# Will this change to a Trainium2 kernel pass its check?

The kernel runs 3 model parts in a row (pythia1b, helium, granmoe) on the 8 cores of one Trainium2 chip. It is written with Tile and Bass and kept as a source tree under src/, which a build step joins into one file. The check builds it, runs it in the instruction-level simulator with the race detector on, and compares the outputs with a reference. The source before the change passes.

## The change

~~~diff
--- a/src/granmoe/plan.py
+++ b/src/granmoe/plan.py
@@ -11,7 +11,7 @@
         self.angles = a("hid", 1024, "g_angles", [P, 2, 32], BF, (0, 2))
         self.w_o = a("mlp", 36864, "g_w_o", [P, 2, 1024], BF, (7, 9))
         self.keys = [a("hm", 3072 * j, f"g_keys{j}", [P, 24, 64], BF, (7, 8)) for j in range(3)]
-        self.v = [a("att", 5376 + 3072 * j, f"g_v{j}", [P, 24, 64], BF, (5, 9)) for j in range(3)]
+        self.v = [a("early", 40960 + 3072 * j, f"g_v{j}", [P, 24, 64], BF, (8, 9)) for j in range(3)]
         self.kt = a("early", 0, "g_kt", [P, PAIRS, KEYS], BF, (8, 9))
         self.y1 = a("early", 14336, "g_y1", [P, K, ROWS], BF, (9, 10))
         self.sq = a("early", 14720, "g_sq", [P, K, ROWS], BF, (9, 9))
--- a/src/helium/plan.py
+++ b/src/helium/plan.py
@@ -14,8 +14,7 @@
         self.h = [a("part", 6144 + 3072 * j, f"h{j}", [P, 8, ROWS], BF, (7, 7)) for j in range(2)]
         self.hid = [a("hid", 384 * f, f"h_hid{f}", [P, ROWS], BF, (7, 8)) for f in range(len(FF))]
         self.part = a("part", 6144, "h_part", [P, 16, ROWS], BF, (8, 9))
-        self.recv = a("early", 8192, "h_recv", [P, 8, 2, ROWS], BF, (9, 10))
-        self.recv_dram = k.nc.dram_tensor("h_recv_dram", [P, 8, 2, ROWS], BF)
+        self.recv = a("att", 5376, "h_recv", [P, 8, 2, ROWS], BF, (5, 10))
         self.last = a("small", 11520, "last_part", [P, 8, 24], BF, (8, 9))
         self.last_recv = a("small", 0, "last_recv", [P, 8, 8, 24], BF, (0, 9))
         self.own = [a("small", 7680 + 384 * j, f"h_own{j}", [P, ROWS], BF, (9, 10)) for j in range(2)]
--- a/src/schedule.py
+++ b/src/schedule.py
@@ -16,8 +16,8 @@
     k = Kernel(tc, ins, outs)
     setup.place(k)
     k.py, k.he, k.gr = PythiaPlan(k), HeliumPlan(k), GranmoePlan(k)
-    targets = [*k.py.recv[LATE], *k.py.recv[EARLY], *k.py.y, k.he.last_recv, k.gr.recv, k.he.all_rows, k.py.all_rows[EARLY]]
-    drams = [k.he.recv_dram[:, :, :, :], k.py.all_rows[LATE][:, :, :, :]]
+    targets = [*k.py.recv[LATE], *k.py.recv[EARLY], *k.py.y, k.he.last_recv, k.he.recv, k.gr.recv, k.he.all_rows, k.py.all_rows[EARLY]]
+    drams = [k.py.all_rows[LATE][:, :, :, :]]
     with tc.manual_schedule():
         k.x = Exchange(k, [t[:] for t in targets] + drams, 14)
         first_rows(k)
@@ -95,7 +95,7 @@
     with Section(k) as s:
         helium_down.tiles(k, s, range(8, 16))
         output.zeros(k, s)
-    k.x.send(k.he.recv_dram[:, :, :, :], k.he.part[:], rearrange="R p (S a) t -> S p R a t")
+    k.x.send(k.he.recv[:], k.he.part[:], rearrange="R p (S a) t -> S p R a t")
 def granmoe(k):
     p = k.py
     k.x.send_home(p.all_rows[LATE][:, :, :, :], p.rows[LATE][:])
@@ -103,8 +103,6 @@
         down.tiles(k, s, EARLY, EVEN)
     k.x.scatter_parts(p.recv[EARLY][0][:], p.part[EARLY][0][:])
     with Section(k) as s:
-        mark = k.stream.load(s, k.he.recv, k.he.recv[:], k.he.recv_dram[:, :, :, :])
-        s.frees(mark, k.he.recv_dram)
         keys.pairs(k, s, range(12))
         down.tiles(k, s, EARLY, ODD[:3])
         h, squared = granmoe_norm.rows(k, s)
~~~

## Review

The change moves g_v from region att to region early and h_recv from region early into region att at byte 5376, and the send goes there without the DRAM tensor h_recv_dram. This look asks how src/schedule.py orders the sections and sends around those tiles.

~~~text
$ cat -n src/schedule.py | sed -n '1,80p'
1	from src.common import rows, setup
2	from src.common.exchange import Exchange
3	from src.common.kernel import Kernel
4	from src.common.names import ACT
5	from src.common.order import Section, wait
6	from src.granmoe import keys, load as granmoe_load, mix as granmoe_mix, norm as granmoe_norm, output, project as granmoe_project
7	from src.granmoe import rotation, scores as granmoe_scores
8	from src.granmoe.plan import Plan as GranmoePlan
9	from src.helium import down as helium_down, fold as helium_fold, gate, load as helium_load, norm as helium_norm
10	from src.helium.plan import Plan as HeliumPlan
11	from src.pythia1b import down, fold, load, mix, norm, project, scores, tables, up
12	from src.pythia1b.config import EARLY, LATE
13	from src.pythia1b.plan import Plan as PythiaPlan
14	EVEN, ODD = range(0, 16, 2), range(1, 16, 2)
15	def run(tc, ins, outs):
16	    k = Kernel(tc, ins, outs)
17	    setup.place(k)
18	    k.py, k.he, k.gr = PythiaPlan(k), HeliumPlan(k), GranmoePlan(k)
19	    targets = [*k.py.recv[LATE], *k.py.recv[EARLY], *k.py.y, k.he.last_recv, k.gr.recv, k.he.all_rows, k.py.all_rows[EARLY]]
20	    drams = [k.he.recv_dram[:, :, :, :], k.py.all_rows[LATE][:, :, :, :]]
21	    with tc.manual_schedule():
22	        k.x = Exchange(k, [t[:] for t in targets] + drams, 14)
23	        first_rows(k)
24	        attention_and_late_rows(k)
25	        late_exchange(k)
26	        helium(k)
27	        granmoe(k)
28	        ends(k)
29	        k.x.close()
30	    k.arena.close()
31	def first_rows(k):
32	    weights = load.weights(k)
33	    setup.early(k)
34	    with Section(k) as s:
35	        load.rows(k, s)
36	        k.stream.batch(s, k.small[0], k.vectors[0].loads(), k.nc.scalar)
37	        k.stream.batch(s, k.small[1], k.vectors[1].loads() + load.angles(k) + granmoe_load.angles(k), k.nc.sync)
38	        k.stream.run(s, weights)
39	        norm.emit(k, s)
40	    load.residual(k)
41	    project.emit(k)
42	    rotation.emit(k)
43	def attention_and_late_rows(k):
44	    p = k.py
45	    with Section(k) as s:
46	        k.stream.run(s, helium_load.gate_up(k, 0))
47	        scores.emit(k, s)
48	        up.tiles(k, s, LATE, (0, 1, 2))
49	        mix.turn(k, s, LATE)
50	        up.tiles(k, s, LATE, (3,))
51	        mix.values(k, s, LATE)
52	        up.tiles(k, s, LATE, (4,))
53	        mix.turn(k, s, EARLY)
54	        up.tiles(k, s, LATE, (5,))
55	        mix.values(k, s, EARLY)
56	        up.tiles(k, s, LATE, (6, 7))
57	        s.frees(k.mark["scores"], p.q, p.k)
58	    with Section(k) as s:
59	        tables.residual(k, s)
60	    for j, which in enumerate((EVEN, ODD)):
61	        with Section(k) as s:
62	            down.tiles(k, s, LATE, which)
63	        k.x.scatter_parts(p.recv[LATE][j][:], p.part[LATE][j][:])
64	def late_exchange(k):
65	    p = k.py
66	    with Section(k) as s:
67	        up.tiles(k, s, EARLY, (0, 1, 2))
68	        fold.tile(k, s, LATE, 0)
69	    k.x.gather_tiles(p.y[0][:], p.own[LATE][0][:])
70	    with Section(k) as s:
71	        fold.tile(k, s, LATE, 1)
72	    k.x.gather_tiles(p.y[1][:], p.own[LATE][1][:])
73	    with Section(k) as s:
74	        up.tiles(k, s, EARLY, (3, 4))
75	        wait(k.nc.sync, k.mark["hid", EARLY, 4])
76	        k.stream.run(s, helium_load.gate_up(k, 1))
77	        up.tiles(k, s, EARLY, (5, 6, 7))
78	        rows.turn(k, s, p.own[LATE], p.rows[LATE])
79	        k.nc.scalar.preload_act_table(ACT.Sqrt)
80	def helium(k):
~~~

The result showed the section order up to late_exchange: tiles p.y[0] and p.y[1] receive one gather_tiles each there, and p.recv[LATE][0] and p.recv[LATE][1] one scatter each before. This look asks what stands in helium, granmoe and ends around the send of h_part and the g_v writes.

~~~text
$ cat -n src/schedule.py | sed -n '80,150p'
80	def helium(k):
81	    with Section(k) as s:
82	        gains = helium_norm.gains(k, s)
83	        gate.emit(k, s, gains, helium_norm.squares(k, s), range(4))
84	    with Section(k) as s:
85	        gate.emit(k, s, None, None, range(4, 7))
86	        keys.pad(k, s)
87	        k.stream.run(s, helium_load.down(k))
88	        k.stream.run(s, granmoe_load.cache(k, "k"))
89	        k.stream.run(s, granmoe_load.projections(k))
90	        k.stream.run(s, granmoe_load.cache(k, "v"))
91	        k.stream.run(s, granmoe_load.output(k))
92	    with Section(k) as s:
93	        helium_down.tiles(k, s, range(8))
94	    k.x.send(k.he.last_recv[:], k.he.last[:], repeat="R p d t -> S p R d t")
95	    with Section(k) as s:
96	        helium_down.tiles(k, s, range(8, 16))
97	        output.zeros(k, s)
98	    k.x.send(k.he.recv_dram[:, :, :, :], k.he.part[:], rearrange="R p (S a) t -> S p R a t")
99	def granmoe(k):
100	    p = k.py
101	    k.x.send_home(p.all_rows[LATE][:, :, :, :], p.rows[LATE][:])
102	    with Section(k) as s:
103	        down.tiles(k, s, EARLY, EVEN)
104	    k.x.scatter_parts(p.recv[EARLY][0][:], p.part[EARLY][0][:])
105	    with Section(k) as s:
106	        mark = k.stream.load(s, k.he.recv, k.he.recv[:], k.he.recv_dram[:, :, :, :])
107	        s.frees(mark, k.he.recv_dram)
108	        keys.pairs(k, s, range(12))
109	        down.tiles(k, s, EARLY, ODD[:3])
110	        h, squared = granmoe_norm.rows(k, s)
111	        down.tiles(k, s, EARLY, ODD[3:4])
112	        root = granmoe_norm.root(k, s, squared)
113	        there = granmoe_project.emit(k, s, h, root)
114	        down.tiles(k, s, EARLY, ODD[4:5])
115	        new = granmoe_project.turn(k, s, there)
116	        down.tiles(k, s, EARLY, ODD[5:6])
117	        there = granmoe_scores.emit(k, s)
118	        down.tiles(k, s, EARLY, ODD[6:8])
119	    k.x.scatter_parts(p.recv[EARLY][1][:], p.part[EARLY][1][:])
120	    with Section(k) as s:
121	        there = granmoe_mix.turn(k, s, there)
122	        there = granmoe_mix.values(k, s, there, new)
123	        output.project(k, s, there)
124	    k.x.send(k.gr.recv[:], k.gr.part[:], repeat="R p n -> S p R n")
125	    with Section(k) as s:
126	        marks = [helium_fold.tile(k, s, j) for j in range(2)]
127	        rows.turn(k, s, k.he.own, k.he.rows, *marks)
128	    k.x.send_home(k.he.all_rows[:], k.he.rows[:])
129	    rows.store(k, p.rows[LATE], p.all_rows[LATE][:, :, :, :], k.outs[0], 192)
130	def ends(k):
131	    p = k.py
132	    with Section(k) as s:
133	        fold.tile(k, s, EARLY, 0)
134	    with Section(k) as s:
135	        there = fold.tile(k, s, EARLY, 1)
136	        rows.turn(k, s, p.own[EARLY], p.rows[EARLY], there)
137	    k.x.send_home(p.all_rows[EARLY][:], p.rows[EARLY][:])
138	    with Section(k) as s:
139	        output.finish(k, s)
140	    k.nc.scalar.dma_start(out=k.outs[2][:, :], in_=k.gr.rows[:])
141	    rows.store(k, k.he.rows, k.he.all_rows[:], k.outs[1], 0)
142	    rows.store(k, p.rows[EARLY], p.all_rows[EARLY][:], k.outs[0], 0)
~~~

The schedule lines gave the order of sections, not byte ranges. This look asks which tiles src/helium/plan.py places in early and att, with which offsets, sizes and phase intervals.

~~~text
$ cat -n src/helium/plan.py | sed -n '1,50p'
1	from src.common.names import BF, F32, P
2	from src.helium.config import FF, K, PARTS, ROWS
3	class Plan:
4	    def __init__(self, k):
5	        a = k.arena.place
6	        self.w_gate = [a("early", at, f"w_gate{i}", [P, K, PARTS[i][1]], BF, (3, 7)) for i, at in enumerate((0, 32768))]
7	        self.w_up = [a("early", at, f"h_w_up{i}", [P, K, PARTS[i][1]], BF, (3, 7)) for i, at in enumerate((16384, 44544))]
8	        self.w_down = [a("mlp", 8192 * (1 + i), f"h_w_down{i}", [P, 2, 2048], BF, (7, 8)) for i in range(3)]
9	        self.w_down.append(a("mlp", 32768, "h_w_down3", [P, 1, 2048], BF, (7, 8)))
10	        self.g = [a("early", 56320 + 768 * i, f"g{i}", [P, ROWS], F32, (7, 7)) for i in range(2)]
11	        self.u = [a("early", 57856 + 768 * i, f"u{i}", [P, ROWS], F32, (7, 7)) for i in range(2)]
12	        self.root = a("early", 59392, "root", [P, ROWS], F32, (7, 7))
13	        self.sq = [a("hm", 9216 + 1536 * i, f"sq{i}", [P, 4, ROWS], BF, (7, 7)) for i in range(2)]
14	        self.h = [a("part", 6144 + 3072 * j, f"h{j}", [P, 8, ROWS], BF, (7, 7)) for j in range(2)]
15	        self.hid = [a("hid", 384 * f, f"h_hid{f}", [P, ROWS], BF, (7, 8)) for f in range(len(FF))]
16	        self.part = a("part", 6144, "h_part", [P, 16, ROWS], BF, (8, 9))
17	        self.recv = a("early", 8192, "h_recv", [P, 8, 2, ROWS], BF, (9, 10))
18	        self.recv_dram = k.nc.dram_tensor("h_recv_dram", [P, 8, 2, ROWS], BF)
19	        self.last = a("small", 11520, "last_part", [P, 8, 24], BF, (8, 9))
20	        self.last_recv = a("small", 0, "last_recv", [P, 8, 8, 24], BF, (0, 9))
21	        self.own = [a("small", 7680 + 384 * j, f"h_own{j}", [P, ROWS], BF, (9, 10)) for j in range(2)]
22	        self.rows = a("small", 10496, "h_rows", [96, 2, 256], BF, (9, 10))
23	        self.all_rows = a("early", 24576, "h_all_rows", [96, 8, 2, 256], BF, (9, 10))
~~~

The schedule lines gave the calls on k.x, not their waits. This look asks how src/common/exchange.py orders a send: what the sender waits for, and what the receivers do before data lands.

~~~text
$ cat -n src/common/exchange.py | sed -n '1,80p'
1	from concourse.replica_groups import get_cc_xor_peer_info
2	from src.common.names import CORES, ENG
3	ALL = [list(range(CORES))]
4	ARMS = 128
5	class Exchange:
6	    def __init__(self, k, targets, slots):
7	        self.k = k
8	        self.guard = k.tc.collective(replica_groups=ALL, shared_outs=targets, sems=slots)
9	        self.cc = self.guard.__enter__()
10	        self.slot = 0
11	    def close(self):
12	        self.guard.__exit__(None, None, None)
13	    def send(self, dst, src, **pattern):
14	        sem = self.cc.sems[self.slot]
15	        self.slot += 1
16	        inc = self.cc.remote_dma_broadcast_einops(dst, src, remote_sem=sem, **pattern)
17	        self.cc.wait_inc(sem, inc, acquire=[dst])
18	    def scatter_parts(self, dst, src):
19	        self.send(dst, src, rearrange="R p S t -> S p R t")
20	    def gather_tiles(self, dst, src):
21	        self.send(dst, src, repeat="R p t -> S p R t")
22	    def send_home(self, dst, src):
23	        sem = self.cc.sems[self.slot]
24	        self.slot += 1
25	        for arm in self.k.tc.SwitchCoreId([ENG.Pool], n=ARMS):
26	            rank = arm.logical % CORES
27	            if rank:
28	                peer = get_cc_xor_peer_info(arm.logical, rank)
29	                self.cc.remote_dma(dst[:, rank], src, remote_sem=sem, pid=peer.peer_pid, routing_id=peer.peer_routing_id, dma_engine_mask=peer.peer_dma_mask)
30	            else:
31	                masks = (get_cc_xor_peer_info(arm.logical + r, r).peer_dma_mask for r in range(1, CORES))
32	                self.cc.wait_inc(sem, sum(mask.bit_count() for mask in masks), acquire=[dst])
33	    def at_home(self, engine):
34	        for arm in self.k.tc.SwitchCoreId([engine], n=ARMS):
35	            if arm.logical % CORES == 0:
36	                yield
~~~

The helium plan gave: in early, w_gate1 at 32768 and h_w_up1 at 44544 stand near the new g_v at 40960. The source of the arena and of the stream has not been printed yet. Which files does src/ contain?

~~~text
$ wc -l src/*
    1 src/NAME
  206 src/build.py
   38 src/common/arena.py
   20 src/common/banks.py
   13 src/common/constants.py
   29 src/common/evacuate.py
   36 src/common/exchange.py
    3 src/common/fold.py
   22 src/common/kernel.py
    8 src/common/matmul.py
    9 src/common/names.py
   52 src/common/order.py
   15 src/common/rms.py
   17 src/common/rows.py
   27 src/common/setup.py
   15 src/common/softmax.py
   24 src/common/stream.py
    7 src/common/transpose.py
   36 src/common/vectors.py
    7 src/granmoe/config.py
   21 src/granmoe/keys.py
   19 src/granmoe/load.py
   33 src/granmoe/mix.py
   34 src/granmoe/norm.py
   32 src/granmoe/output.py
   30 src/granmoe/plan.py
   46 src/granmoe/project.py
   17 src/granmoe/rotation.py
   11 src/granmoe/scores.py
    5 src/helium/config.py
   21 src/helium/down.py
   12 src/helium/fold.py
   37 src/helium/gate.py
   15 src/helium/load.py
   26 src/helium/norm.py
   23 src/helium/plan.py
   15 src/main.py
   12 src/pythia1b/config.py
   19 src/pythia1b/down.py
   11 src/pythia1b/fold.py
   25 src/pythia1b/load.py
   32 src/pythia1b/mix.py
   65 src/pythia1b/norm.py
   39 src/pythia1b/plan.py
   64 src/pythia1b/project.py
   14 src/pythia1b/rotary.py
   24 src/pythia1b/scores.py
   24 src/pythia1b/tables.py
   17 src/pythia1b/up.py
  142 src/schedule.py
 1470 total
~~~

The result named src/common/arena.py, src/common/stream.py and src/common/order.py. This look asks how the arena orders tiles that share bytes and what the phase pair does.

~~~text
$ cat -n src/common/arena.py | sed -n '1,38p'
1	from concourse import mybir
2	from src.common.names import BF, F32
3	REGIONS = {
4	    "const": 2816,
5	    "late": 12288,
6	    "small": 12288,
7	    "mlp": 73728,
8	    "early": 61440,
9	    "hm": 12288,
10	    "att": 14592,
11	    "hid": 6144,
12	    "part": 12288,
13	    "tail": 4864,
14	}
15	class Arena:
16	    def __init__(self, nc):
17	        self.nc = nc
18	        self.base, at = (nc.sbuf_base + 31) // 32 * 32, 0
19	        self.guard = nc.sbuf_tensor("arena", [128, sum(REGIONS.values())], mybir.dt.uint8)
20	        self.guard.__enter__()
21	        self.start = {}
22	        for name, size in REGIONS.items():
23	            self.start[name] = at
24	            at += size
25	        self.placed = []
26	    def close(self):
27	        self.guard.__exit__(None, None, None)
28	    def place(self, region, at, name, shape, dtype, phases):
29	        size = {BF: 2, F32: 4}[dtype]
30	        for n in shape[1:]:
31	            size *= n
32	        assert at % 32 == 0 and at + size <= REGIONS[region], (name, at, size, REGIONS[region])
33	        lo = self.start[region] + at
34	        for other, a, b, life in self.placed:
35	            if lo < b and a < lo + size:
36	                assert phases[0] > life[1] or life[0] > phases[1], f"{name} {phases} meets {other} {life}"
37	        self.placed.append((name, lo, lo + size, phases))
38	        return self.nc.alloc_sbuf_tensor_at(name, shape, dtype, offset=self.base + lo)
~~~

The arena lines in the file list were counted at 38, and the stream file at 24. This look asks which engine queues a streamed load and what wait or release it carries.

~~~text
$ cat -n src/common/stream.py | sed -n '1,24p'
1	from src.common.order import Count, wait
2	LANES = 8
3	class Stream:
4	    def __init__(self, k):
5	        self.nc = k.nc
6	        self.lanes = [Count(k.tc, f"lane{i}") for i in range(LANES)]
7	        self.last = [None] * LANES
8	        self.turn = 0
9	    def load(self, s, tensor, dst, src, queue=None):
10	        i = self.turn % LANES
11	        self.turn += 1
12	        queue = queue or self.nc.sync
13	        wait(queue, self.last[i])
14	        self.last[i] = self.lanes[i].up(queue.dma_start(out=dst, in_=src), by=16)
15	        s.frees(self.last[i], tensor)
16	        return self.last[i]
17	    def batch(self, s, count, loads, queue):
18	        for _, dst, src in loads:
19	            mark = count.up(queue.dma_start(out=dst, in_=src), by=16)
20	        s.frees(mark, *(tensor for tensor, _, _ in loads))
21	        return mark
22	    def run(self, s, loads):
23	        for tensor, dst, src in loads:
24	            self.load(s, tensor, dst, src)
~~~

The list of files showed src/common/order.py with 52 lines, and Section and wait come from it. This look asks what a Section does with marks, what frees does, and how wait works.

~~~text
$ cat -n src/common/order.py | sed -n '1,52p'
1	class Count:
2	    def __init__(self, tc, name):
3	        self.name, self.sem = name, tc.alloc_semaphore(name)
4	        self.n = 0
5	        self.entry = 0
6	        self.seen = {}
7	    def up(self, inst, after=None, by=1):
8	        if after is not None and after[1] > after[0].entry:
9	            inst.wait_op(after[0].sem, after[1] - after[0].entry, "sem-ge")
10	        inst.then_inc(self.sem, by)
11	        self.n += by
12	        return self, self.n
13	def wait(engine, *marks):
14	    for mark in marks:
15	        if mark is None:
16	            continue
17	        count, value = mark
18	        if value > count.entry and value > count.seen.get(engine, 0):
19	            engine.wait_ge(count.sem, value - count.entry)
20	            count.seen[engine] = value
21	class Section:
22	    def __init__(self, k):
23	        self.k, self.done, self.last, self.constants = k, {}, {}, {}
24	    def __enter__(self):
25	        for count in self.k.counts:
26	            count.entry = count.n
27	            count.seen = {}
28	        self.guard = self.k.tc.tile_critical(done=self.done)
29	        self.guard.__enter__()
30	        self.banks = {}
31	        self.k.section = self
32	        return self
33	    def frees(self, mark, *tensors):
34	        count, value = mark
35	        assert value > count.entry, "a mark from before this section"
36	        for t in tensors:
37	            before = self.last.get((t.name, count.name))
38	            self.last[t.name, count.name] = (count, max(value, before[1] if before else 0), t)
39	    def __exit__(self, *exc):
40	        if exc[0] is None:
41	            for bank in self.banks.values():
42	                if bank.free is not None and bank.free[1] > bank.free[0].entry:
43	                    self.frees(bank.free, bank.tensor)
44	            for count, value, t in self.last.values():
45	                self.done.setdefault((count.sem, value - count.entry), []).append(t[:])
46	            for count in self.k.counts:
47	                if count.n > count.entry:
48	                    self.done.setdefault((count.sem, count.n - count.entry), [])
49	            if self.done:
50	                self.done[next(iter(self.done))].extend(t[:] for t in self.constants.values())
51	            self.k.section = None
52	        return self.guard.__exit__(*exc)
~~~

The list of files showed src/helium/gate.py with 37 lines, and the weights w_gate1 and h_w_up1 stand in the bytes of the new g_v. This look asks where the reads of those weights end and what they free.

~~~text
$ cat -n src/helium/gate.py | sed -n '1,37p'
1	from src.common.names import ACT, ALU, P
2	from src.common.order import wait
3	from src.helium.config import FF, K, ROWS
4	def half(k, s, bank, w, f, at, marks=None):
5	    nc, p, n = k.nc, k.he, FF[f]
6	    wait(nc.tensor, bank.free)
7	    order = [2 * r + j for j in range(2) for r in range(8)]
8	    for i, c in enumerate(order):
9	        wait(nc.tensor, marks and marks[i])
10	        inst = nc.tensor.matmul(bank.f[0:n, at:at + ROWS], lhsT=w[f // 4][:, c, f % 4 * P:f % 4 * P + n], rhs=p.h[c % 2][:, c // 2, :], start=i == 0, stop=i == K - 1)
11	    return k.pe.up(inst)
12	def finish(k, s, bank, f, up, root):
13	    nc, p, n = k.nc, k.he, FF[f]
14	    g, u = p.g[f % 2], p.u[f % 2]
15	    wait(nc.vector, up, root, k.mark.get(("g", f % 2)))
16	    a = k.dve.up(nc.vector.tensor_tensor(out=g[0:n], in0=bank.f[0:n, 0:ROWS], in1=p.root[0:n], op=ALU.mult))
17	    wait(nc.scalar, a)
18	    b = k.act.up(nc.scalar.activation(out=g[0:n], in_=g[0:n], func=ACT.Silu))
19	    bank.free = k.dve.up(nc.vector.tensor_tensor(out=u[0:n], in0=bank.f[0:n, ROWS:2 * ROWS], in1=p.root[0:n], op=ALU.mult))
20	    wait(nc.vector, b, bank.free)
21	    there = k.dve.up(nc.vector.tensor_tensor(out=p.hid[f][0:n], in0=g[0:n], in1=u[0:n], op=ALU.mult))
22	    k.mark["g", f % 2] = there
23	    s.frees(there, p.hid[f], g, u, p.root)
24	    s.frees(b, g)
25	def emit(k, s, gains, squares, which):
26	    p = k.he
27	    for f in which:
28	        bank = k.banks.next(s)
29	        half(k, s, bank, p.w_gate, f, 0, gains if f == 0 else None)
30	        if f == 0:
31	            next(squares), next(squares)
32	        up = half(k, s, bank, p.w_up, f, ROWS)
33	        if f == 0:
34	            next(squares), next(squares)
35	            k.mark["root"] = next(squares)
36	        finish(k, s, bank, f, up, k.mark["root"])
37	    s.frees(up, p.w_gate[f // 4], p.w_up[f // 4], *p.h)
~~~

The arena checks phase pairs at placement; Stream.load waits just for its own lane; Section marks releases at its end. Schedule lines 85 and 90 put the gate reads and the g_v loads in one section, so a wait on sync matters. Which lines of src/ wait on sync or use it?

~~~text
$ grep -rnE 'nc\.sync|wait\(queue|wait\(k\.nc' src
src/schedule.py:37:        k.stream.batch(s, k.small[1], k.vectors[1].loads() + load.angles(k) + granmoe_load.angles(k), k.nc.sync)
src/schedule.py:75:        wait(k.nc.sync, k.mark["hid", EARLY, 4])
src/common/evacuate.py:27:    wait(k.nc.vector, ready)
src/common/stream.py:12:        queue = queue or self.nc.sync
src/common/stream.py:13:        wait(queue, self.last[i])
src/common/rows.py:15:        k.nc.sync.dma_start(out=out[:, 0:256].rearrange("(t p) f -> p t f", p=Q), in_=rows[:])
src/common/rows.py:17:            k.nc.sync.dma_start(out=out[Q * t:Q * t + Q, 256:].rearrange("p (r f) -> p r f", f=256), in_=others[:, 1:8, t])
src/pythia1b/norm.py:5:    wait(k.nc.vector, k.mark["x", i])
src/pythia1b/norm.py:39:    wait(k.nc.tensor, bank.free)
src/pythia1b/project.py:36:        wait(k.nc.vector, there)
src/pythia1b/project.py:37:        wait(k.nc.scalar, there)
src/pythia1b/project.py:40:        wait(k.nc.vector, there)
src/pythia1b/project.py:41:        wait(k.nc.scalar, there)
src/pythia1b/project.py:46:        wait(k.nc.vector, tables.angles(k, s))
src/granmoe/project.py:28:    wait(nc.sync, vbank.free)
~~~

The bytes at risk are 40960 to 50176 of early, and h_w_up1 starts among them at 44544. Which pages of docs/ describe tile_critical or overlapping tensors?

~~~text
$ grep -rnE 'race detector|tile_critical|overlap.*(tensor|tile|address)|happens-before|stale|now another' docs
(library or docs, not printed)
~~~

The grep pointed to docs/trainium-docs/programming-models/02-tile.md lines 118 to 154: the body of a tile_critical section is raw code, and Tile adds no waits among its own instructions. This look asks what the rules after line 140 say about aliases.

~~~text
$ cat -n docs/trainium-docs/programming-models/02-tile.md | sed -n '116,178p'
(library or docs, not printed)
~~~

02-tile.md line 118 says that Tile adds no waits among the instructions of a tile_critical body. The g_v loads stand in the section of the gate reads, and no printed wait joins them. Does the check report that pair, and under which name?

## Verdict

1. The change moves g_v to early 40960 to 50176 (3 x 3072) and sends h_recv straight to att at 5376, without the DRAM copy.
2. Hazard A, g_v against helium weights. w_gate1 starts at early 32768, and h_w_up1 starts at 44544, in the bytes of g_v. gate.py line 10 reads them on PE for f 4 to 6 (schedule line 85). Line 90 loads g_v in the same section, on sync.
3. 02-tile.md says that Tile adds no waits among the instructions of a body, so none between aliases there either. Stream.load (line 13) waits for its own lane; helium and granmoe load.py add no wait on sync. The arena compares phases (7 before 8) and adds no wait. Hazard A should fire.
4. Hazard B, fold without the copy's mark: exchange.py line 17 acquires dst, which gives the reads their wait. Hazard B is likely closed.
5. Hazard A weighs most: the unordered PE read and DMA write should be reported as a data race. A bad read remains possible if the load lands first.

Forecast: data race.

## The check

~~~text
tile_stack_pythia1b_helium_granmoe.py: 48 modules, 1310 lines
E   concourse.bass_interp.WorkerRaceCondition: Worker process crashed during simulation: 1 (exit code 1), 2 (exit code 1), 3 (exit code 1), 4 (exit code 1), 5 (exit code 1), 6 (exit code 1), 7 (exit code 1), 8 (exit code 1)
E   Worker 1 raised bass_rust.RaceCondition: Single-core race (core 0)
E   READ(timed_kernel/w_gate1_177) without proper synchronization with prior op WRITE(timed_kernel/g_v0_218) that updates lane7 to 80, but this READ only waited on lane7 >= 48. The prior op is SDMA packets on HWDGE queue of SP (qSPDynamicHW) engines 0,1,2,3,4,5,6,7,8,9,10,11,12,13,14,15 (#53 on engine 0).
E   Prior Instruction I-1852 :  SP DMACopy wait:S[lane7]>=64 out=[dt.bfloat16@timed_kernel/g_v0_218_set:[[1536, 128], [64, 24], [1, 64]]] in=[dt.bfloat16@granmoe_v_past_set:[[64, 128], [20480, 24], [1, 64]]] queue=qSPDynamicHW mode=Copy oob_is_err=True cce_op=AluOpType.bypass single_packet=False ant_dge_precooked=True  update:S[lane7]+=16 layer=timed_kernel
E   Current Instruction I-1724 :  PE Matmult out=[dt.float32@bank2_set:[[512, 128], [1, 192]]] in=[dt.bfloat16@timed_kernel/h0_191_set+1152:[[1536, 128], [1, 192]], dt.bfloat16@timed_kernel/w_gate1_177_set+4416:[[5888, 128], [1, 128]]] start_tensor_calc=False stop_tensor_calc=False tile_size=(128, 128) tile_position=(0, 0)  layer=timed_kernel
E   Prior WRITE AP: PhysicalAccessPattern(ap=[[1536, 128], [64, 24], [1, 64]], offset=0, dtype=dt.bfloat16, dynamic_ap_info=None, memref='timed_kernel/g_v0_218', memsetref='timed_kernel/g_v0_218_set', shape_register=None, bass_ap=None)
E   Current READ AP: PhysicalAccessPattern(ap=[[5888, 128], [1, 128]], offset=4416, dtype=dt.bfloat16, dynamic_ap_info=None, memref='timed_kernel/w_gate1_177', memsetref='timed_kernel/w_gate1_177_set', shape_register=None, bass_ap=None)
E   Shadow view of prior WRITE:1047
E   Shadow view of current READ:1177
E   Prior Instruction Traceback:
E     File "test_sim_stack_pythia1b_helium_granmoe.py", line 1161, in test_tile_stack_pythia1b_helium_granmoe
E       _rtest()
E     File "test_sim_stack_pythia1b_helium_granmoe.py", line 867, in test_tile_stack_pythia1b_helium_granmoe
E       _ret = tile_stack_pythia1b_helium_granmoe_kernel(tc, ins, outs)
E     File "src/main.py:15, in tile_stack_pythia1b_helium_granmoe_kernel
E       schedule__run(tc, ins, outs)
E     File "src/schedule.py:26, in schedule__run
E       schedule__helium(k)
E     File "src/schedule.py:90, in schedule__helium
E       k.stream.run(s, granmoe_load__cache(k, "v"))
E     File "src/common/stream.py:24, in run
E       self.load(s, tensor, dst, src)
E     File "src/common/stream.py:14, in load
E       self.last[i] = self.lanes[i].up(queue.dma_start(out=dst, in_=src), by=16)
E   Current Instruction Traceback:
E     File "test_sim_stack_pythia1b_helium_granmoe.py", line 1161, in test_tile_stack_pythia1b_helium_granmoe
E       _rtest()
E     File "test_sim_stack_pythia1b_helium_granmoe.py", line 867, in test_tile_stack_pythia1b_helium_granmoe
E       _ret = tile_stack_pythia1b_helium_granmoe_kernel(tc, ins, outs)
E     File "src/main.py:15, in tile_stack_pythia1b_helium_granmoe_kernel
E       schedule__run(tc, ins, outs)
E     File "src/schedule.py:26, in schedule__run
E       schedule__helium(k)
E     File "src/schedule.py:85, in schedule__helium
E       helium_gate__emit(k, s, None, None, range(4, 7))
E     File "src/helium/gate.py:29, in helium_gate__emit
E       helium_gate__half(k, s, bank, p.w_gate, f, 0, gains if f == 0 else None)
E     File "src/helium/gate.py:10, in helium_gate__half
E       inst = nc.tensor.matmul(bank.f[0:n, at:at + helium_config__ROWS], lhsT=w[f // 4][:, c, f % 4 * common_names__P:f % 4 * common_names__P + n], rhs=p.h[c % 2][:, c // 2, :], start=i == 0, stop=i == helium_config__K - 1)
E   caused by RuntimeError: in instruction I-1724: OpDebugInfo(OpDebugInfoData { op_name: None, tensorizer_id: None, filename: Some("tile_stack_pythia1b_helium_granmoe.py"), lineno: Some(778), bass_funcname: Some("helium_gate__half"), kernel_name: Some("test_tile_stack_pythia1b_helium_granmoe:timed_kernel"), 
E   (The other workers' errors are in this exception's `raised`, and on stderr.)
1 failed
~~~

## Finding the cause

The check reports the g_v pair as RaceCondition, with I-1852, the g_v0 load of schedule line 90, against I-1724, a w_gate1 matmul of gate.py line 10. Does a wait of sync on the last gate matmul order this pair, and does a later check then show another hazard?

The race detector names a PE read of w_gate1 (gate.py line 10, from schedule line 85) and the sync load of g_v0 (stream.py line 14, from schedule line 90). The changed line in granmoe/plan.py puts g_v at early 40960 to 50176. w_gate1 spans 32768 to 44544 and h_w_up1 44544 to 56320, so g_v0 lies on w_gate1, g_v1 on both and g_v2 on h_w_up1. Both accesses stand in one section, and Tile adds no wait between instructions of its body. The load waits for lane7 at 64, an earlier load, and not for PE; the matmul waited for lane7 at 48, while the g_v0 load raises it to 80. Nothing orders the overwrite behind the matmul.

~~~diff
--- a/src/helium/gate.py
+++ b/src/helium/gate.py
@@ -35,4 +35,5 @@
             k.mark["root"] = next(squares)
         finish(k, s, bank, f, up, k.mark["root"])
     s.frees(up, p.w_gate[f // 4], p.w_up[f // 4], *p.h)
+    return up
 
--- a/src/schedule.py
+++ b/src/schedule.py
@@ -82,11 +82,12 @@
         gains = helium_norm.gains(k, s)
         gate.emit(k, s, gains, helium_norm.squares(k, s), range(4))
     with Section(k) as s:
-        gate.emit(k, s, None, None, range(4, 7))
+        gated = gate.emit(k, s, None, None, range(4, 7))
         keys.pad(k, s)
         k.stream.run(s, helium_load.down(k))
         k.stream.run(s, granmoe_load.cache(k, "k"))
         k.stream.run(s, granmoe_load.projections(k))
+        wait(k.nc.sync, gated)
         k.stream.run(s, granmoe_load.cache(k, "v"))
         k.stream.run(s, granmoe_load.output(k))
     with Section(k) as s:
~~~

The check likely passes: sync waits for the last h_w_up1 matmul before it issues the three g_v loads, and PE runs the w_gate1 reads ahead of that matmul. The direct send into h_recv over the old attention bytes is the part not yet proven, and likely ordered by the earlier exchanges.

~~~text
tile_stack_pythia1b_helium_granmoe.py: 48 modules, 1312 lines
Relative error of output 0 in the simulator: 4.121e-03
Relative error of output 1 in the simulator: 4.894e-03
Relative error of output 2 in the simulator: 5.015e-03
1 passed
~~~

The fix was run again with one part left out at a time (lines of the changed kernel):
- src/helium/gate.py:38: needed; without it: E   concourse.bass_interp.WorkerRaceCondition: Worker process crashed during simulation: 1 (exit code 1), 2 (exit code 1), 3 (exit code 1), 4 (exit code 1), 5 (exit code 1), 6 (exit code 1), 7 (exit c
- src/schedule.py:85: needed; without it: E   NameError: name 'gated' is not defined
- src/schedule.py:90: needed; without it: E   concourse.bass_interp.WorkerRaceCondition: Worker process crashed during simulation: 1 (exit code 1), 2 (exit code 1), 3 (exit code 1), 4 (exit code 1), 5 (exit code 1), 6 (exit code 1), 7 (exit c

## Why

The change in src/granmoe/plan.py puts g_v at early 40960 to 50176, over bytes of w_gate1 (32768 to 44544) and h_w_up1 (44544 to 56320). One section of src/schedule.py reads those weights on PE (line 85) and loads g_v on the sync queue (line 90). The g_v0 load waited for lane7 at 64, an earlier load's count, and not for the gate matmuls. The first run raised RaceCondition on w_gate1 against g_v0; with sync waiting for the last gate matmul the kernel passed, and leaving that wait out raised WorkerRaceCondition again. The runs do not isolate g_v1 and g_v2.

Here the g_v loads held in att, away from the gate weights in early, raced when they went over weights read in the same section, and held there once sync waited for the last of those reads.

Read before the verdict: src/schedule.py:1-80, src/schedule.py:80-150, src/helium/plan.py:1-50, src/common/exchange.py:1-80, src/common/arena.py:1-38, src/common/stream.py:1-24, src/common/order.py:1-52, src/helium/gate.py:1-37, docs/trainium-docs/programming-models/02-tile.md:116-178.
